# Will this change to a Trainium2 kernel pass its check?

The kernel runs 3 model parts in a row (nemotron, olmoe, olmo) on the 8 cores of one Trainium2 chip. It is written with Tile and Bass and kept as a source tree under src/, which a build step joins into one file. The check builds it, runs it in the instruction-level simulator with the race detector on, and compares the outputs with a reference. The source before the change passes.

## The change

~~~diff
--- a/src/olmo/plan.py
+++ b/src/olmo/plan.py
@@ -22,8 +22,8 @@
     "const": Span(R4, 9216, "e.expand", "o.finish"),
     "small": Span(R6, 5984, "e.expand", "o.finish"),
 }
-SHORT = ("xt", "v", "t", "kt", "et", "mixt", "mt", "hidt", "warm")
-LONG = ("qk", "ss", "col", "rot", "s", "mix", "den", "gain", "y", "x1", "gu", "z", "sum")
+SHORT = ("xt", "qk", "ss", "col", "rot", "v", "t", "kt", "et", "mixt", "mt", "hidt", "warm")
+LONG = ("s", "mix", "den", "gain", "y", "x1", "gu", "z", "sum")
 BANKS = {
     "short": (0, 1, 2), **dict.fromkeys(SHORT, "short"),
     "long": (3, 4, 5, 6, 7), **dict.fromkeys(LONG, "long"),
--- a/src/olmo/scores.py
+++ b/src/olmo/scores.py
@@ -6,14 +6,14 @@
     L.kt_slots = [area.slots(NT, [128, NJ, 128], BF16, "kt") for area in (L.sb.kt_even, L.sb.kt_odd)]
     L.kt = [keys_transpose(L, g) for g in range(NT)]
 def all_scores(L):
-    open_scores(L)
+    for g in range(NT, NG):
+        if g == 2 * NT - 1:
+            finish_qk(L)
+        L.kt.append(keys_transpose(L, g))
+        if g % NT == NT - 1:
+            scores(L, g // NT - 1)
+    scores(L, NR - 1)
     project_v(L)
-    for rnd in range(1, NR):
-        L.kt += [keys_transpose(L, g) for g in range(NT * rnd, NT * (rnd + 1))]
-        if rnd == 1:
-            finish_qk(L)
-        scores(L, rnd - 1)
-    scores(L, NR - 1)
 def keys_transpose(L, g):
     kt = next(L.kt_slots[g // NT % 2])
     in_banks(L, "kt", kt[:], 4 if g == NG - 1 else 8, transposed(L, L.w["k_past"][g]), BF16)
--- a/src/olmo/values.py
+++ b/src/olmo/values.py
@@ -3,15 +3,18 @@
 from src.common.norms import times
 from src.common.pe import accumulate, by_dve, in_banks, transposed
 from src.common.softmax import exp_rows
-from src.olmo.config import B, GP, HD, HL, NG, NJ1, PAIRS, SCALE
+from src.olmo.config import B, GP, HD, HL, NG, NJ, NJ1, PAIRS, SCALE
 def mix(L, meanwhile):
     softmax(L)
     transpose_weights(L)
+    L.ps_mix = L.ps("mix", [128, PAIRS])
     for g in range(NG):
-        weighted_values(L, g)
+        weighted_values(L, g, L.w["v_past"][g], range(NJ), start=True, stop=False)
         if g == 3:
             denominators(L)
             meanwhile()
+    for g in range(NG):
+        weighted_values(L, g, [L.v_new[:, g, :]], [NJ], start=False, stop=True)
     mix_to_rows(L)
 def softmax(L):
     nc, tile = L.nc, L.sb.weights.tile
@@ -42,12 +45,10 @@
     nc.tensor.matmul(ps[:], L.c.ones_f[:], diag[:], start=True, stop=True)
     L.rden = tile([128, PAIRS], F32, "rden")
     nc.vector.tensor_copy(L.rden[:], ps[:])
-def weighted_values(L, g):
-    if g == 0:
-        L.ps_mix = L.ps("mix", [128, PAIRS])
+def weighted_values(L, g, values, slots, **flags):
     cols = slice(g * GP, (g + 1) * GP)
-    values = [*L.w["v_past"][g], L.v_new[:, g, :]]
-    accumulate(L.nc, L.ps_mix[:, cols], ((v, L.et[:, j, cols]) for j, v in enumerate(values)))
+    pairs = ((v, L.et[:, j, cols]) for v, j in zip(values, slots))
+    accumulate(L.nc, L.ps_mix[:, cols], pairs, skip_group_check=True, **flags)
 def mix_to_rows(L):
     nc, tile = L.nc, L.sb.weights.tile
     mt = tile([128, HL, B], BF16, "mixt")
--- a/src/schedule.py
+++ b/src/schedule.py
@@ -16,7 +16,7 @@
 from src.olmo.mlp import mlp
 from src.olmo.plan import BANKS as O_BANKS
 from src.olmo.project import project as o_project
-from src.olmo.scores import all_scores, first_keys
+from src.olmo.scores import all_scores, first_keys, open_scores
 from src.olmo.values import mix
 from src.olmoe import attend as e_attend
 from src.olmoe import finish as e_finish
@@ -85,13 +85,14 @@
         o_loads.load_cache(o, e.y_moves)
         e_finish.finish(e, o.x_halves)
         enter("o.start")
+        o_prepare.build_rotation(o)
         first_keys(o)
+        open_scores(o)
         o_qkv.take_x(o)
         o_qkv.project_qk(o)
         e_finish.collect(e)
 def olmo(enter, e, o, p):
     with o.xchg.block("olmo", o_qkv.make_room(o), o_finish.TRANSFERS):
-        o_prepare.build_rotation(o)
         o_qkv.rotate_qk(o)
         enter("o.attend")
         all_scores(o)
~~~

## Review

The diff moves the qk, ss, col and rot banks, splits the value accumulation and reorders the olmo start. This read asks how src/olmo/plan.py lays out spans and banks.

~~~text
$ cat -n src/olmo/plan.py | sed -n '1,60p'
1	from src.common.arena import LOW, MID, R2, R3, R4, R5, R6, SIDE, Span
2	from src.common.base import KIB
3	AREAS = {
4	    "w_qkv": Span(MID, 24 * KIB, "e.down", "o.attend"),
5	    "keys_first": Span(MID + 24 * KIB, 16 * KIB, "e.down", "o.attend"),
6	    "keys": Span(MID + 40 * KIB, 32 * KIB, "e.finish", "o.attend"),
7	    "values": Span(LOW, 48 * KIB, "e.finish", "o.values"),
8	    "w_o": Span(MID, 8 * KIB, "o.values", "o.project"),
9	    "gate_up": Span(MID + 8 * KIB, 64 * KIB, "o.values", "o.mlp"),
10	    "w_down": Span(LOW, 32 * KIB, "o.project", "o.mlp"),
11	    "sums": Span(R2 + 10272, 384, "e.gather", "o.attend"),
12	    "shared": Span(R3, 9216, "o.start", "o.finish"),
13	    "shared_late": Span(R2, 6176, "o.start", "o.finish"),
14	    "x_halves": Span(SIDE + 24 * KIB, 8 * KIB, "e.gather", "o.start"),
15	    "x": Span(R2 + 6176, 4096, "o.start", "o.mlp"),
16	    "work": Span(R5, 5632, "o.start", "o.values"),
17	    "kt_even": Span(LOW + 48 * KIB, 16 * KIB, "o.start", "o.attend"),
18	    "kt_odd": Span(SIDE + 16 * KIB, 16 * KIB, "o.attend", "o.attend"),
19	    "weights": Span(LOW + 48 * KIB, 16 * KIB, "o.values", "o.values"),
20	    "mlp": Span(SIDE + 8 * KIB, 24 * KIB, "o.project", "o.finish"),
21	    "rows": Span(LOW + 32 * KIB, 10 * KIB, "o.mlp", "o.finish"),
22	    "const": Span(R4, 9216, "e.expand", "o.finish"),
23	    "small": Span(R6, 5984, "e.expand", "o.finish"),
24	}
25	SHORT = ("xt", "v", "t", "kt", "et", "mixt", "mt", "hidt", "warm")
26	LONG = ("qk", "ss", "col", "rot", "s", "mix", "den", "gain", "y", "x1", "gu", "z", "sum")
27	BANKS = {
28	    "short": (0, 1, 2), **dict.fromkeys(SHORT, "short"),
29	    "long": (3, 4, 5, 6, 7), **dict.fromkeys(LONG, "long"),
30	}
~~~

The diff moves open_scores from all_scores to the start phase. This read asks what open_scores and the other functions of src/olmo/scores.py allocate and issue.

~~~text
$ cat -n src/olmo/scores.py | sed -n '1,70p'
1	from src.common.base import BF16
2	from src.common.pe import in_banks, transposed
3	from src.olmo.config import NG, NJ, NR, NT
4	from src.olmo.qkv import finish_qk, project_v
5	def first_keys(L):
6	    L.kt_slots = [area.slots(NT, [128, NJ, 128], BF16, "kt") for area in (L.sb.kt_even, L.sb.kt_odd)]
7	    L.kt = [keys_transpose(L, g) for g in range(NT)]
8	def all_scores(L):
9	    open_scores(L)
10	    project_v(L)
11	    for rnd in range(1, NR):
12	        L.kt += [keys_transpose(L, g) for g in range(NT * rnd, NT * (rnd + 1))]
13	        if rnd == 1:
14	            finish_qk(L)
15	        scores(L, rnd - 1)
16	    scores(L, NR - 1)
17	def keys_transpose(L, g):
18	    kt = next(L.kt_slots[g // NT % 2])
19	    in_banks(L, "kt", kt[:], 4 if g == NG - 1 else 8, transposed(L, L.w["k_past"][g]), BF16)
20	    return kt
21	def open_scores(L):
22	    L.ps_s = [L.ps("s", [128, 512 if k < 4 else 128]) for k in range(5)]
23	    a = L.mask_a[:].rearrange("p s i -> p (s i)")
24	    for k, ps in enumerate(L.ps_s):
25	        b = L.mask_b[:, :4] if k < 4 else L.mask_b[:, 4:]
26	        for t in range(NT):
27	            L.nc.tensor.matmul(ps[32 * t : 32 * t + 32, :], a, b, start=True, stop=False)
28	def scores(L, rnd):
29	    last = rnd == NR - 1
30	    for k, ps in enumerate(L.ps_s):
31	        for t in range(NT):
32	            g = NT * rnd + t
33	            cols = L.kt[g][:, 4 * k : 4 * k + 4, :] if k < 4 else L.kt_new[:, g]
34	            L.nc.tensor.matmul(ps[32 * t : 32 * t + 32, :], L.qm[:, rnd, t, :], cols, start=False, stop=last)
~~~

plan.py gives five long banks, and open_scores takes five s tiles. Hazards: banks 3 to 7 taken while OLMoE still uses them, qk/ss/col/rot sharing banks 0 to 2 with kt, order cycles. What does src/schedule.py issue from line 80 on?

~~~text
$ cat -n src/schedule.py | sed -n '80,125p'
80	        o_prepare.make_constants(o)
81	        enter("e.down")
82	        o_loads.load_first(o)
83	        e_down(e)
84	        enter("e.finish")
85	        o_loads.load_cache(o, e.y_moves)
86	        e_finish.finish(e, o.x_halves)
87	        enter("o.start")
88	        first_keys(o)
89	        o_qkv.take_x(o)
90	        o_qkv.project_qk(o)
91	        e_finish.collect(e)
92	def olmo(enter, e, o, p):
93	    with o.xchg.block("olmo", o_qkv.make_room(o), o_finish.TRANSFERS):
94	        o_prepare.build_rotation(o)
95	        o_qkv.rotate_qk(o)
96	        enter("o.attend")
97	        all_scores(o)
98	        enter("o.values")
99	        o_loads.load_out_gate_up(o)
100	        mix(o, lambda: e_finish.store(e, o.xn[:]))
101	        enter("o.project")
102	        o_project(o)
103	        enter("o.mlp")
104	        mlp(o)
105	        enter("o.finish")
106	        o_finish.finish(o)
107	        p.settle(read=(o.row_b,), written=(o.ss_mine, o.a_mine, o.b_mine, o.z_mine, o.d_mine, o.v_new))
~~~

The olmo scores code imports finish_qk and project_v from src/olmo/qkv.py. Which tiles and banks do project_qk, rotate_qk, finish_qk and project_v there use?

~~~text
$ cat -n src/olmo/qkv.py | sed -n '1,80p'
1	from src.common.base import ACT, ALU, BF16, F32, N_CORES
2	from src.common.constants import clear
3	from src.common.norms import inverse_sqrt, share_sums, totals_along
4	from src.common.pe import accumulate, in_banks
5	from src.olmo.config import B, D, DC, GP, HD, HL, NG, NL, NR, NT, ROW, ROWS2, SG
6	def make_early_room(L):
7	    L.x_halves = L.sb.x_halves.tile([B, 2 * D], BF16, "x_halves")
8	    L.ss_all = L.sb.sums.tile([N_CORES, 2 * B], F32, "ss_all")
9	    return L.x_halves, L.ss_all
10	def make_room(L):
11	    tile, late = L.sb.shared.tile, L.sb.shared_late.tile
12	    L.a_all = tile([B, N_CORES, NL], BF16, "a_all")
13	    L.b_all = tile([B, N_CORES, ROW], F32, "b_all")
14	    L.z_all = late([B, N_CORES, NL], BF16, "z_all")
15	    L.d_all = late([ROWS2, 4, ROW], F32, "d_all")
16	    clear(L.nc, L.d_all)
17	    L.v_dram = L.nc.dram_tensor("v_new_rows", [B, NL], BF16)
18	    return L.a_all, L.b_all, L.z_all, L.d_all
19	def take_x(L):
20	    nc, x = L.nc, L.x_halves
21	    L.xt = L.sb.work.tile([128, DC, B], BF16, "xt")
22	    def both_halves(ps, c):
23	        accumulate(nc, ps, ((x[:, D * t + c : D * (t + 1) : DC], L.c.ident[:B, :B]) for t in range(2)))
24	    in_banks(L, "xt", L.xt[:], DC // 2, both_halves)
25	    L.xn = L.sb.x.tile([B, D], BF16, "xn")
26	    nc.vector.tensor_tensor(L.xn[:], x[:, 0:D], x[:, D : 2 * D], ALU.add)
27	def project_qk(L):
28	    nc, work = L.nc, L.sb.work.tile
29	    L.ps_qk = L.ps("qk", [128, 2 * HL, B])
30	    for t, name in enumerate(("w_q", "w_k")):
31	        for h in range(HL):
32	            pairs = ((w[:, h * HD : (h + 1) * HD], L.xt[:, c, :]) for c, w in enumerate(L.w[name]))
33	            accumulate(nc, L.ps_qk[:, HL * t + h, :], pairs)
34	    sq = work([128, 2 * HL, B], BF16, "sq")
35	    nc.scalar.activation(sq[:], L.ps_qk[:], ACT.Square)
36	    ps_ss = L.ps("ss", [1, 2, B])
37	    accumulate(nc, ps_ss[:], ((L.c.ones[:, 0:1], sq[:, h :: HL, :]) for h in range(HL)))
38	    L.ss_mine = share_sums(L, L.ss_all, ps_ss[:].rearrange("o t b -> o (t b)"), L.sb.work, nc.vector.tensor_copy)
39	def rotate_qk(L):
40	    nc, work = L.nc, L.sb.work.tile
41	    qkg = work([128, 2 * HL, B], F32, "qkg")
42	    nc.vector.tensor_tensor(qkg[:], L.ps_qk[:], L.gqk.unsqueeze(2).to_broadcast([128, 2 * HL, B]), ALU.mult)
43	    ps = L.ps("rot", [128, 2 * HL, B])
44	    nc.tensor.matmul(ps[:], L.rot[:], qkg[:], start=True, stop=True)
45	    L.qk_rot = work([128, 2 * HL, B], F32, "qk_rot")
46	    nc.scalar.copy(L.qk_rot[:], ps[:])
47	def project_v(L):
48	    nc = L.nc
49	    ps_v = L.ps("v", [B, NL])
50	    accumulate(nc, ps_v[:], ((L.xt[:, c, :], w) for c, w in enumerate(L.w["w_v"])))
51	    vn = L.sb.work.tile([B, NL], BF16, "vn")
52	    nc.scalar.copy(vn[:], ps_v[:])
53	    nc.gpsimd.dma_start(out=L.v_dram[:, :], in_=vn[:])
54	    src = L.v_dram.rearrange("b n -> (b n)").rearrange("(g i e) -> i g e", g=NG, i=GP)
55	    nc.gpsimd.dma_start(out=L.v_new[0:128:SG, :, :], in_=src)
56	def finish_qk(L):
57	    nc, work = L.nc, L.sb.work.tile
58	    ps_t = L.ps("t", [128, 2, B])
59	    totals_along(L, ps_t[:].rearrange("p t b -> p (t b)"), L.ss_all[:])
60	    r = work([128, 2, B], F32, "r_qk")
61	    inverse_sqrt(nc, r[:], ps_t[:], L.eps, 1.0 / D)
62	    factor = lambda t: r[:, t, :].unsqueeze(2).to_broadcast([128, B, HL])
63	    heads = lambda t: L.qk_rot[:, HL * t : HL * (t + 1), :].rearrange("p h b -> p b h")
64	    qt = work([128, B, HL], BF16, "qt")
65	    nc.vector.tensor_tensor(qt[:], heads(0), factor(0), ALU.mult)
66	    q = qt[:].rearrange("p b h -> p (b h)").rearrange("p (s t i) -> p s t i", s=NR, t=NT)
67	    for s in range(NR):
68	        nc.vector.tensor_copy(L.qm[:, s, :, GP * s : GP * (s + 1)], q[:, s])
69	    new = L.kt_new[:].rearrange("p g i s -> p (g i) s")[:, :, 0].rearrange("p (b h) -> p b h", h=HL)
70	    nc.vector.tensor_tensor(new, heads(1), factor(1), ALU.mult)
~~~

The diff calls build_rotation before first_keys, where the source calls it inside the olmo block. Which inputs, engines and PSUM names does build_rotation in src/olmo/prepare.py use, and where are mask_a and mask_b made?

~~~text
$ cat -n src/olmo/prepare.py | sed -n '1,80p'
1	from src.common.base import ALU, BF16, F32
2	from src.common.constants import clear, select
3	from src.common.pe import row_to_all
4	from src.common.stream import Load
5	from src.olmo.config import B, EPS, GP, HD, HL, NEG, NG, NL, NR, NT, SG
6	def load_small_inputs(L):
7	    ins = L.ins
8	    L.row_b = L.sb.small.tile([1, 6, 128], BF16, "row_b")
9	    L.row_g = L.sb.small.tile([1, 2, NL], BF16, "row_g")
10	    loads = []
11	    for k, name in enumerate(("cos", "sin")):
12	        loads += [Load(L.row_b, ins[name][:, :], L.row_b[:, k, 64 * h : 64 * h + 64]) for h in range(2)]
13	    for k, name in ((2, "g_qn"), (4, "g_kn")):
14	        gains = ins[name][:].rearrange("(o h e) -> o h e", o=1, h=HL)
15	        loads.append(Load(L.row_b, gains, L.row_b[:, k : k + 2, :]))
16	    for k, name in enumerate(("g_a2", "g_m2")):
17	        loads.append(Load(L.row_g, ins[name][:].unsqueeze(0), L.row_g[:, k, :]))
18	    L.stream.small("o", loads)
19	def make_constants(L):
20	    nc, tile = L.nc, L.sb.const.tile
21	    L.eps = tile([128, 1], F32, "o_eps")
22	    nc.gpsimd.memset(L.eps[:], EPS)
23	    L.kt_new = tile([128, NG, GP, SG], BF16, "kt_new")
24	    L.qm = tile([128, NR, NT, 32], BF16, "qm")
25	    L.v_new = tile([128, NG, HD], BF16, "v_new")
26	    clear(nc, L.kt_new, L.qm, L.v_new)
27	    a = L.mask_a = tile([128, NT, GP], BF16, "mask_a")
28	    nc.gpsimd.memset(a[:], NEG)
29	    select(nc, a[:], a[:], [[0, NT], [-1, GP]], ALU.not_equal, 1)
30	    select(nc, a[:], a[:], [[0, NT], [0, GP]], ALU.is_ge, -1, base=GP)
31	    b = L.mask_b = tile([128, 5, GP, SG], BF16, "mask_b")
32	    nc.gpsimd.memset(b[:], 1.0)
33	    select(nc, b[:], b[:], [[0, 5], [-1, GP], [0, SG]], ALU.is_equal, 1)
34	    select(nc, b[:, 4], b[:, 4], [[0, GP], [-1, SG]], ALU.is_ge, -SG, base=SG * GP, fill=1.0)
35	    L.perm_f = tile([128, NR, NT, GP], F32, "perm_f")
36	    L.perm = L.sb.small.tile([128, NR, NT, GP], BF16, "perm")
37	    by_row = L.c.ident_f[:].rearrange("p (t s i) -> p s t i", t=NT, s=4)[:, :NR]
38	    for t in (L.perm_f, L.perm):
39	        nc.gpsimd.tensor_copy(t[:], by_row)
40	def build_rotation(L):
41	    nc, tile, ident = L.nc, L.sb.const.tile, L.c.ident_f
42	    nc.vector.tensor_scalar(L.row_b[:, 1, 64:128], L.row_b[:, 1, 64:128], -1.0, None, ALU.mult)
43	    ps = L.ps("col", [128, 6])
44	    for k in range(6):
45	        nc.tensor.matmul(ps[:, k : k + 1], L.row_b[:, k, :], L.c.ones[0:1, 0:1], start=True, stop=True)
46	    cols = tile([128, 6], F32, "cols")
47	    nc.vector.tensor_copy(cols[:], ps[:])
48	    L.gqk = cols[:, 2:6]
49	    L.rot = tile([128, 128], F32, "o_rot")
50	    nc.vector.tensor_scalar(L.rot[:], ident[:], cols[:, 0:1], None, ALU.mult)
51	    for lo in (0, 64):
52	        to, hi = L.rot[:, lo : lo + 64], slice(64 - lo, 128 - lo)
53	        nc.vector.scalar_tensor_tensor(to, ident[:, hi], cols[:, 1:2], to, ALU.mult, ALU.add)
54	def build_gains(L):
55	    ps = L.ps("gain", [B, 2, NL])
56	    row_to_all(L.nc, ps[:].rearrange("b k n -> b (k n)"), L.row_g[:].rearrange("o k n -> o (k n)"), L.c.ones[0:1, :B])
57	    L.gains = L.sb.small.tile([B, 2, NL], BF16, "gains")
58	    L.nc.vector.tensor_copy(L.gains[:], ps[:])
~~~

accumulate, in_banks, transposed and by_dve are imported from src/common/pe.py. Which start and stop flags does accumulate give each product, and how are banks taken there?

~~~text
$ cat -n src/common/pe.py | sed -n '1,65p'
1	from src.common.base import ACT, ALU, F32, bcast_mid
2	def accumulate(nc, out, pairs, start=True, stop=True, each=None, **how):
3	    pairs = list(pairs)
4	    for i, (lhsT, rhs) in enumerate(pairs):
5	        last = nc.tensor.matmul(
6	            out, lhsT=lhsT, rhs=rhs, start=start and i == 0, stop=stop and i == len(pairs) - 1, **how
7	        )
8	        if each:
9	            each(last)
10	    return last
11	def side_by_side(nc, out, width, pairs, start=True, stop=True):
12	    for i, (lhsT, rhs) in enumerate(pairs):
13	        nc.tensor.matmul(
14	            out[:, i * width : (i + 1) * width], lhsT=lhsT, rhs=rhs, start=start and i == 0, stop=stop,
15	            skip_group_check=True,
16	        )
17	def copy_by(nc, k):
18	    return nc.scalar.copy if k % 2 else nc.vector.tensor_copy
19	def in_banks(L, name, out, size, fill, dtype=F32, move=None):
20	    n = out.shape[1]
21	    for k, at in enumerate(range(0, n, size)):
22	        part = out[:, at : min(at + size, n)]
23	        ps = L.ps(name, list(part.shape), dtype)
24	        for i in range(part.shape[1]):
25	            fill(ps[:, i], at + i)
26	        if move:
27	            last = move(k, part, ps[:])
28	        else:
29	            last = copy_by(L.nc, k)(out=part, in_=ps[:])
30	        first = last if at == 0 else first
31	    return first
32	def transposed(L, blocks, ident=None):
33	    ident = L.c.ident[:] if ident is None else ident
34	    return lambda ps, i: L.nc.tensor.transpose(ps, blocks[i], ident)
35	def move_scaled(nc, k, out, ps, gain):
36	    if k % 2 == 0:
37	        return nc.vector.tensor_tensor(out=out, in0=ps, in1=bcast_mid(gain, out.shape[2]), op=ALU.mult)
38	    for j in range(out.shape[1]):
39	        last = nc.scalar.activation(out=out[:, j], in_=ps[:, j], func=ACT.Copy, scale=gain[:, j : j + 1])
40	    return last
41	def times_gain(L, gain, size):
42	    return lambda k, out, ps: move_scaled(L.nc, 0, out, ps, gain[:, size * k : size * (k + 1)])
43	def by_dve(L):
44	    return lambda _, out, ps: L.nc.vector.tensor_copy(out, ps)
45	def row_to_all(nc, ps, row, ones):
46	    nc.tensor.matmul(ps, lhsT=ones, rhs=row, start=True, stop=True)
47	def spread_rows(nc, ps, rows, spread):
48	    accumulate(nc, ps, ((spread[:, j], rows[:, j]) for j in range(8)))
49	def keep_warm(L, n, bank="warm", behind=None):
50	    if not n:
51	        return
52	    nc, zeros, cols = L.nc, L.c.zeros, L.warm_cols
53	    ps = L.ps(bank)
54	    if behind is not None:
55	        k = behind.shape[0]
56	        nc.tensor.matmul(ps[:, :8], lhsT=zeros[:k, :128], rhs=behind, start=True, stop=True)
57	    for _ in range(n):
58	        nc.tensor.matmul(ps[:, 0:cols], lhsT=zeros[:, 0:128], rhs=zeros[:, 0:cols], start=True, stop=True)
~~~

The diff splits weighted_values into past and new passes over one mix bank, a further hazard: a start flag in one column group may affect partial sums of another. What does the unchanged src/olmo/values.py do?

~~~text
$ cat -n src/olmo/values.py | sed -n '1,65p'
1	from src.common.base import ALU, AXIS, BF16, F32
2	from src.common.exchange import SLOTS
3	from src.common.norms import times
4	from src.common.pe import accumulate, by_dve, in_banks, transposed
5	from src.common.softmax import exp_rows
6	from src.olmo.config import B, GP, HD, HL, NG, NJ1, PAIRS, SCALE
7	def mix(L, meanwhile):
8	    softmax(L)
9	    transpose_weights(L)
10	    for g in range(NG):
11	        weighted_values(L, g)
12	        if g == 3:
13	            denominators(L)
14	            meanwhile()
15	    mix_to_rows(L)
16	def softmax(L):
17	    nc, tile = L.nc, L.sb.weights.tile
18	    mx = tile([128, 5], F32, "mx")
19	    for k, ps in enumerate(L.ps_s):
20	        nc.vector.tensor_reduce(mx[:, k : k + 1], ps[:], AXIS.X, ALU.max)
21	    m, nb = tile([128, 1], F32, "m"), tile([128, 1], F32, "nb")
22	    nc.vector.tensor_reduce(m[:], mx[:], AXIS.X, ALU.max)
23	    times(nc, nb[:], m[:], -SCALE)
24	    L.e = tile([128, NJ1 * 128], BF16, "e")
25	    L.sums = tile([128, 5], F32, "sums")
26	    for k, ps in enumerate(L.ps_s):
27	        e = L.e[:, 512 * k : 512 * k + (512 if k < 4 else 128)]
28	        exp_rows(nc, e, ps[:], nb[:], L.sums[:, k : k + 1], scale=SCALE)
29	def transpose_weights(L):
30	    L.et = L.sb.weights.tile([128, NJ1, PAIRS], BF16, "et")
31	    blocks = [L.e[:, 128 * j : 128 * (j + 1)] for j in range(NJ1)]
32	    transpose = transposed(L, blocks, L.perm[:].rearrange("p s t i -> p (s t i)"))
33	    in_banks(L, "et", L.et[:], (NJ1 + 1) // 2, transpose, BF16, by_dve(L))
34	def denominators(L):
35	    nc, tile = L.nc, L.sb.weights.tile
36	    den = tile([128, 1], F32, "den")
37	    nc.vector.tensor_reduce(den[:], L.sums[:], AXIS.X, ALU.add)
38	    nc.vector.reciprocal(den[:], den[:])
39	    diag = tile([128, PAIRS], F32, "diag_den")
40	    times(nc, diag[:], L.perm_f[:].rearrange("p s t i -> p (s t i)"), den[:])
41	    ps = L.ps("den", [128, PAIRS])
42	    nc.tensor.matmul(ps[:], L.c.ones_f[:], diag[:], start=True, stop=True)
43	    L.rden = tile([128, PAIRS], F32, "rden")
44	    nc.vector.tensor_copy(L.rden[:], ps[:])
45	def weighted_values(L, g):
46	    if g == 0:
47	        L.ps_mix = L.ps("mix", [128, PAIRS])
48	    cols = slice(g * GP, (g + 1) * GP)
49	    values = [*L.w["v_past"][g], L.v_new[:, g, :]]
50	    accumulate(L.nc, L.ps_mix[:, cols], ((v, L.et[:, j, cols]) for j, v in enumerate(values)))
51	def mix_to_rows(L):
52	    nc, tile = L.nc, L.sb.weights.tile
53	    mt = tile([128, HL, B], BF16, "mixt")
54	    nc.vector.tensor_tensor(
55	        mt[:], L.ps_mix[:].rearrange("p (b h) -> p h b", h=HL), L.rden[:].rearrange("p (b h) -> p h b", h=HL), ALU.mult
56	    )
57	    L.a_mine = tile([B, HL * HD], BF16, "a_mine")
58	    rows = L.a_mine[:].rearrange("b (h e) -> b h e", h=HL)
59	    in_banks(L, "mixt", rows, HL, transposed(L, [mt[:, h, :] for h in range(HL)]), BF16, by_dve(L))
60	    L.xchg.gather(L.a_all[:], L.a_mine[:], SLOTS)
~~~

What do the docs say about the reach of a start flag in PSUM?

~~~text
$ grep -rnE 'zero.?region|pending.?zero|start=True|start flag|skip_group_check|has_written|accumulat.*bank' docs
(library or docs, not printed)
~~~

schedule.py line 91 runs e_finish.collect after first_keys, now also after the five s banks are taken. Does src/olmoe/finish.py ask there for PSUM that s would hold?

~~~text
$ cat -n src/olmoe/finish.py | sed -n '1,80p'
1	from src.common.base import ALU, BF16
2	from src.common.routes import store_on_rank0
3	from src.olmoe.config import DT, F, NEXT_T, T, TEAM
4	TRANSFERS = 2 + TEAM
5	def make_room(L):
6	    L.hid_all = L.sb.hid_all.tile([128, TEAM, F], BF16, "hid_all")
7	    L.full = [[L.sb.full.tile([T, DT], BF16, f"full{t}{m}") for m in range(TEAM)] for t in range(2)]
8	    halves = [t for team in L.full for t in team]
9	    for t in halves:
10	        L.nc.gpsimd.memset(t[:], 0.0)
11	    return L.hid_all, *halves
12	def finish(L, x_next):
13	    L.xchg.hand_on(x_next, slice(0, NEXT_T), L.y[0:NEXT_T, :].unsqueeze(1))
14	def collect(L):
15	    groups = [(m, m + TEAM) if m else (TEAM,) for m in range(TEAM)]
16	    L.xchg.collect_by_ports(lambda r: L.full[r // TEAM][r % TEAM], L.y, groups, first=NEXT_T)
17	def store(L, x_next):
18	    moves = [(L.out[0:NEXT_T, :], x_next)]
19	    for m in range(TEAM):
20	        mine = L.full[0][m] if m else L.y
21	        res = L.sb.out.tile([T, DT], BF16, f"res{m}")
22	        L.nc.vector.tensor_tensor(out=res[:], in0=mine[:], in1=L.full[1][m][:], op=ALU.add)
23	        moves.append((L.out[NEXT_T:, DT * m : DT * (m + 1)], res[NEXT_T:]))
24	    store_on_rank0(L.tc, moves)
~~~

02-psum.md lines 154 to 173 say a start flag clears the accumulate bits of its whole bank on the touched quadrants, so mix is a live risk. The pe.py lines show accumulate giving start to its first product alone, stop to its last alone, and skip_group_check to each through the keywords. Do 02-psum.md lines 105 to 175 let a later start=False product add onto an older group, with the check skipped?

~~~text
$ cat -n docs/trainium-docs/memories/02-psum.md | sed -n '105,175p'
(library or docs, not printed)
~~~

The values.py lines use NG, GP and PAIRS for the mix groups, and the diff adds NJ. What numbers do these names have in src/olmo/config.py, and how many groups share the mix bank?

~~~text
$ grep -rnE = src/olmo/config.py
2:B = 48
3:D = 2048
4:DC = D // 128
5:HL = 2
6:HD = 128
7:S = 256
8:NL = HL * HD
9:FL = 1024
10:FB = FL // 128
11:PAIRS = B * HL
12:GP = 8
13:NG = PAIRS // GP
14:SG = 128 // GP
15:NJ = S // SG
16:NJ1 = NJ + 1
17:EPS = 1e-06
18:SCALE = 0.088388348
19:NT = 4
20:NR = NG // NT
21:NEG = -(2.0**100)
22:ROW = NL // 2 + 2
23:ROWS2 = 64 + B
25:    cols = (None, EVERY)
~~~

02-psum.md confirms it: skipped products open no group, a clear bit means overwrite, no error. config.py gives NG 12 groups of GP 8 in 96 columns. collect names no PSUM. How do the banks rotate in src/common/arena.py, which plan.py imports?

~~~text
$ cat -n src/common/arena.py | sed -n '40,76p'
40	    def slots(self, n, shape, dtype, name):
41	        for turn in range(1 << 30):
42	            yield self.tile(shape, dtype, name, at=turn % n * bytes_of(shape, dtype))
43	class Banks:
44	    def __init__(self, arena, plan):
45	        self.arena, self.plan, self.turns = arena, plan, Counter()
46	        for name in plan:
47	            assert isinstance(plan[name], int) or self._ring(name), f"{name} has no banks"
48	    def _ring(self, name):
49	        while isinstance(self.plan[name], str):
50	            name = self.plan[name]
51	        return name
52	    def __call__(self, name, shape=None, dtype=F32):
53	        ring = self._ring(name)
54	        bank = self.plan[ring]
55	        if not isinstance(bank, int):
56	            bank = bank[self.turns[ring] % len(bank)]
57	            self.turns[ring] += 1
58	        shape = shape or [128, BANK_BYTES // (2 if dtype == BF16 else 4)]
59	        return self.arena.psum.tile(shape, dtype, name=f"ps_{name}", offset=BANK_BYTES * bank)
60	class Arena:
61	    def __init__(self, sbuf, psum, plans):
62	        self.sbuf, self.psum, self.plans, self.now = sbuf, psum, plans, STAGES[0]
63	        spans = {f"{layer}.{name}": span for layer, plan in plans.items() for name, span in plan.items()}
64	        for name, span in spans.items():
65	            assert span.at % 32 == 0 and span.at + span.size <= SBUF_BYTES, f"{name} is outside SBUF"
66	        for (a, one), (b, other) in combinations(spans.items(), 2):
67	            assert not one.meets(other), f"{a} and {b} share bytes in one stage"
68	    def enter(self, stage):
69	        assert STAGES.index(stage) >= STAGES.index(self.now), f"{stage} comes before {self.now}"
70	        self.now = stage
71	    def areas(self, layer):
72	        return SimpleNamespace(**{k: Area(self, f"{layer}.{k}", span) for k, span in self.plans[layer].items()})
73	@contextmanager
74	def open_arena(tc, plans):
75	    with tc.tile_pool(name="sbuf", bufs=1) as sbuf, tc.psum_pool(name="psum", bufs=1) as psum:
76	        yield Arena(sbuf, psum, plans)
~~~

Banks is a round robin; col and kt come before qk, and mix falls on bank 3, den on bank 4. ps_mix is one F32 tile of 96 columns at one bank's offset, so the twelve mix groups meet in one bank. The question is now whether the run shows wrong values.

## Verdict

1. The change moves qk, ss, col and rot to banks 0 to 2, opens s in o.start, puts project_v last and splits mix into past and new passes.
2. Bank waits: Banks is a round robin (arena.py 52-59). From o.start, col takes 1 turn, kt 8, xt 2, then qk, ss and rot 3; bank 2 of qk returns at the next kt, after rotate_qk read it. The five s tiles keep banks 3 to 7, and collect names no PSUM. Tile's own lowering was not read, so a cycle is unlikely but open.
3. Key slots: scores(0) comes at g 7, before g 8 reuses its slot; finish_qk comes before it. project_v still precedes o.values in program order; its DMA wait was not read, likely tracked by Tile.
4. The weightiest: mix. Before, each of 12 groups finished its 17 products before the next start. Now each group's start clears the accumulate bits of the whole bank on all touched quadrants (02-psum.md 126-129), so after the first pass the bits are set for group 11 alone. The second pass uses start=False: groups 0 to 10 are overwritten by the v_new product, losing the past values. skip_group_check silences the error (lines 169, 173). The denominators still cover all keys, so the olmo output is wrong.

Forecast: wrong values.

## The check

~~~text
tile_stack_nemotron_olmoe_olmo.py: 49 modules, 2601 lines
Relative error of output 0 in the simulator: 6.282e-03
Relative error of output 1 in the simulator: 7.243e-03
Relative error of output 2 in the simulator: 5.634e-01
E   AssertionError: relative error 5.633664e-01 > 2e-2 in output 2
E   assert 0.5633663750736251 < 0.02
1 failed
~~~

## Finding the cause

The run gave output 2 a relative error of 5.634e-01, with outputs 0 and 1 within bounds, so the values were wrong. At which lines does the changed src/olmo/values.py now pass the start flags?

~~~text
$ cat -n src/olmo/values.py | sed -n '1,55p'
1	from src.common.base import ALU, AXIS, BF16, F32
2	from src.common.exchange import SLOTS
3	from src.common.norms import times
4	from src.common.pe import accumulate, by_dve, in_banks, transposed
5	from src.common.softmax import exp_rows
6	from src.olmo.config import B, GP, HD, HL, NG, NJ, NJ1, PAIRS, SCALE
7	def mix(L, meanwhile):
8	    softmax(L)
9	    transpose_weights(L)
10	    L.ps_mix = L.ps("mix", [128, PAIRS])
11	    for g in range(NG):
12	        weighted_values(L, g, L.w["v_past"][g], range(NJ), start=True, stop=False)
13	        if g == 3:
14	            denominators(L)
15	            meanwhile()
16	    for g in range(NG):
17	        weighted_values(L, g, [L.v_new[:, g, :]], [NJ], start=False, stop=True)
18	    mix_to_rows(L)
19	def softmax(L):
20	    nc, tile = L.nc, L.sb.weights.tile
21	    mx = tile([128, 5], F32, "mx")
22	    for k, ps in enumerate(L.ps_s):
23	        nc.vector.tensor_reduce(mx[:, k : k + 1], ps[:], AXIS.X, ALU.max)
24	    m, nb = tile([128, 1], F32, "m"), tile([128, 1], F32, "nb")
25	    nc.vector.tensor_reduce(m[:], mx[:], AXIS.X, ALU.max)
26	    times(nc, nb[:], m[:], -SCALE)
27	    L.e = tile([128, NJ1 * 128], BF16, "e")
28	    L.sums = tile([128, 5], F32, "sums")
29	    for k, ps in enumerate(L.ps_s):
30	        e = L.e[:, 512 * k : 512 * k + (512 if k < 4 else 128)]
31	        exp_rows(nc, e, ps[:], nb[:], L.sums[:, k : k + 1], scale=SCALE)
32	def transpose_weights(L):
33	    L.et = L.sb.weights.tile([128, NJ1, PAIRS], BF16, "et")
34	    blocks = [L.e[:, 128 * j : 128 * (j + 1)] for j in range(NJ1)]
35	    transpose = transposed(L, blocks, L.perm[:].rearrange("p s t i -> p (s t i)"))
36	    in_banks(L, "et", L.et[:], (NJ1 + 1) // 2, transpose, BF16, by_dve(L))
37	def denominators(L):
38	    nc, tile = L.nc, L.sb.weights.tile
39	    den = tile([128, 1], F32, "den")
40	    nc.vector.tensor_reduce(den[:], L.sums[:], AXIS.X, ALU.add)
41	    nc.vector.reciprocal(den[:], den[:])
42	    diag = tile([128, PAIRS], F32, "diag_den")
43	    times(nc, diag[:], L.perm_f[:].rearrange("p s t i -> p (s t i)"), den[:])
44	    ps = L.ps("den", [128, PAIRS])
45	    nc.tensor.matmul(ps[:], L.c.ones_f[:], diag[:], start=True, stop=True)
46	    L.rden = tile([128, PAIRS], F32, "rden")
47	    nc.vector.tensor_copy(L.rden[:], ps[:])
48	def weighted_values(L, g, values, slots, **flags):
49	    cols = slice(g * GP, (g + 1) * GP)
50	    pairs = ((v, L.et[:, j, cols]) for v, j in zip(values, slots))
51	    accumulate(L.nc, L.ps_mix[:, cols], pairs, skip_group_check=True, **flags)
52	def mix_to_rows(L):
53	    nc, tile = L.nc, L.sb.weights.tile
54	    mt = tile([128, HL, B], BF16, "mixt")
55	    nc.vector.tensor_tensor(
~~~

How does the working code of src/nemotron/down.py share a bank among several sums?

~~~text
$ cat -n src/nemotron/down.py | sed -n '8,32p'
8	    L.recv = [L.sb.recv.tile([128, N_CORES, T], BF16, f"recv{g}") for g in range(3)]
9	    L.rest = L.sb.rest.tile([TH, 4, N_CORES, 128], BF16, "rest")
10	    return (*L.recv, L.rest)
11	def contract(L):
12	    for g in range(3):
13	        part = down(L, g)
14	        L.xchg.scatter(L.recv[g][:], part[:], SLICES)
15	def down(L, g):
16	    nc = L.nc
17	    part = L.sb.part.tile([128, N_CORES, T], BF16, f"part{g}")
18	    banks, w = [L.ps("down") for _ in range(4)], L.w["w_down", g]
19	    def out(c):
20	        return banks[c % 4][:, c // 4 * 256 : c // 4 * 256 + T]
21	    def mm(c, i):
22	        return nc.tensor.matmul(
23	            out(c), lhsT=w[i][:, c * 128 : (c + 1) * 128], rhs=L.hid[i][:],
24	            start=i == 0 and c < 4, stop=i == FF_T - 1, skip_group_check=True,
25	        )
26	    with relay(L, f"n_down{g}", read=(*L.wd_tiles[g], *L.hid), moved=(part, *banks)) as by_hand:
27	        for i in range(6):
28	            for c in range(N_CORES):
29	                mm(c, i)
30	        for c in range(N_CORES):
31	            if c >= 4:
32	                by_hand.pe_waits(c % 2, (c - 4) // 2 + 1)
~~~

values.py line 12 passes start=True for each g, and down.py line 24 sets start on the first four chunks, one for each bank, with the later chunks joining with start False. The question is whether start on group 0 alone restores output 2.

The message names output 2, the olmo output, at relative error 5.634e-01 against 2e-2. All NG = 12 column groups of ps_mix lie in one PSUM bank. Line 12 of src/olmo/values.py gives each group's first product start=True, which clears the accumulate bits of the whole bank on the quadrants written, not just of eight columns. After the loop of lines 11 to 15 the bits are set for group 11 alone. Line 17 then adds the new values with start=False: groups 0 to 10 find their bits clear, so the product overwrites the past sums. skip_group_check=True on line 51 hides the error. Before the change, a group finished all its products before the next start, so the cleared bits did no harm. The split into two passes, lines 12 and 17, set it off.

~~~diff
--- a/src/olmo/values.py
+++ b/src/olmo/values.py
@@ -9,7 +9,7 @@
     transpose_weights(L)
     L.ps_mix = L.ps("mix", [128, PAIRS])
     for g in range(NG):
-        weighted_values(L, g, L.w["v_past"][g], range(NJ), start=True, stop=False)
+        weighted_values(L, g, L.w["v_past"][g], range(NJ), start=g == 0, stop=False)
         if g == 3:
             denominators(L)
             meanwhile()
~~~

The check likely passes. Group 0's start clears the bank once; the first product of groups 1 to 11 finds clear bits and overwrites, later ones add, and the new-value products add to all twelve groups. Output 2 likely falls under 2e-2, and outputs 0 and 1 likely stay as they were.

~~~text
tile_stack_nemotron_olmoe_olmo.py: 49 modules, 2601 lines
Relative error of output 0 in the simulator: 6.282e-03
Relative error of output 1 in the simulator: 7.243e-03
Relative error of output 2 in the simulator: 8.839e-03
1 passed
~~~

## Why

In src/olmo/values.py the change sums ps_mix in two passes, past values, then new ones. Its twelve column groups share one PSUM bank, and each group's first past product carried start=True. By 02-psum.md, on TRN2 that flag clears the accumulate bits of the whole 2 KiB bank that holds the output's start address, on the 32-partition quadrants written; a start=False product then overwrites where the bit is clear and adds where it is set. So the new values replaced the past sums of groups 0 to 10. Output 2 failed at 5.634e-01; with start=True left to group 0 alone, it passed at 8.839e-03. That run isolates the flag; the bits are not printed.

In these versions, ps_mix held where no other group's start=True fell between a group's first and last product, and failed where one did.

Read before the verdict: src/olmo/plan.py:1-60, src/olmo/scores.py:1-70, src/schedule.py:80-125, src/olmo/qkv.py:1-80, src/olmo/prepare.py:1-80, src/common/pe.py:1-65, src/olmo/values.py:1-65, src/olmoe/finish.py:1-80, docs/trainium-docs/memories/02-psum.md:105-175, src/common/arena.py:40-76.
